# Will this change to a Trainium2 kernel pass its check?

The kernel runs 3 model parts in a row (pe, gru, lumina) on the 8 cores of one Trainium2 chip. It is written with Tile and Bass and kept as a source tree under src/, which a build step joins into one file. The check builds it, runs it in the instruction-level simulator with the race detector on, and compares the outputs with a reference. The source before the change passes.

## The change

~~~diff
--- a/src/common/exchange.py
+++ b/src/common/exchange.py
@@ -13,11 +13,4 @@
         body()
         n = cc.remote_dma_broadcast_einops(recv, send, remote_sem=cc.sems[0], repeat=pattern)
         return cc.wait_inc(cc.sems[0], n, acquire=[recv], block_collective=hold)
-def publish(tc, sends, wholes, stream="outputs", body=nothing):
-    with tc.collective(replica_groups=ALL, shared_outs=wholes, sems=1, stream=stream) as cc:
-        body()
-        n = 0
-        for recv, send, pattern, sizes in sends:
-            n += cc.remote_dma_broadcast_einops(recv, send, remote_sem=cc.sems[0], repeat=pattern, sizes=sizes)
-        cc.wait_inc(cc.sems[0], n, acquire=wholes)
 
--- a/src/common/first.py
+++ b/src/common/first.py
@@ -1,15 +1,16 @@
 from concourse import mybir
 from concourse.libnrt import get_dma_mask_from_physical, logical_to_physical_core_id
 from concourse.replica_groups import CoreAddress
-from src.common.exchange import ALL
+from src.common.exchange import ALL, nothing
 CORES, NODE = 8, 128
 def route(core):
     rank = core % CORES
     there = logical_to_physical_core_id(core - rank, 0)
     return rank, CoreAddress.from_physical(there), get_dma_mask_from_physical(logical_to_physical_core_id(core, 0), there)
-def to_first(tc, sends, wholes, stream):
+def to_first(tc, sends, wholes, stream, body=nothing):
     total = len(sends) * sum(bin(route(core)[2]).count("1") for core in range(CORES))
     with tc.collective(replica_groups=ALL, shared_outs=wholes, sems=1, stream=stream) as cc:
+        body()
         for arm in tc.SwitchCoreId([mybir.EngineType.Pool], n=NODE):
             rank, first, mask = route(arm.logical)
             for place, source in sends:
--- a/src/lumina/out.py
+++ b/src/lumina/out.py
@@ -1,8 +1,11 @@
-from src.common import exchange
 from src.lumina import config as c
-def send(tc, t, body):
-    sends = [(t["lout"][:, :, c.W * g : c.W * g + c.W], t["ly"][32 * g : 32 * g + 32, :], "R (n i) f -> S (R i) n f", {"n": 2}) for g in range(4)]
-    exchange.publish(tc, sends, [t["lout"][:, :, :]], None, body)
+def sends(t):
+    out = []
+    for g in range(4):
+        for n in range(2):
+            place = lambda rank, n=n, g=g: t["lout"][16 * rank : 16 * rank + 16, n, c.W * g : c.W * g + c.W]
+            out.append((place, t["ly"][32 * g + 16 * n : 32 * g + 16 * n + 16, :]))
+    return out
 def store(nc, t, out, here):
     rows = out.rearrange("(n p) d -> p n d", n=2)
     nc.sync.dma_start(out=rows[:, 0, :], in_=t["lout"][:, 0, :], cond=here[0])
--- a/src/schedule.py
+++ b/src/schedule.py
@@ -58,6 +58,6 @@
         order.behind(tc, store, arrived, "output stores run beside lumina's MLP, not beside its exchanges")
     sections.feed_forward(tc, a, t, k, stream, tk)
     exchange.scatter(tc, [(t["lpr"][:, u, :], t[f"lps{u}"][:, :]) for u in range(2)], "R (S i) f -> S (R i) f")
-    l_out.send(tc, t, lambda: sections.finish(tc, a, t, k))
+    to_first(tc, l_out.sends(t), [t["lout"][:, :, :]], "y2", lambda: sections.finish(tc, a, t, k))
     l_out.store(nc, t, outs[2], (pid == 0, pid_act == 0))
 
~~~

## Review

The diff replaces exchange.publish for lumina's last output with to_first on stream "y2", and passes a body and lambda places. The question is which lines of src/ define or call to_first, publish, l_out, and name the tiles lout and ly, and where "y2" is used.

~~~text
$ grep -rnE 'to_first|publish|l_out|"lout"|"ly"|y2|nothing' src
src/pe/front.py:11:LATE = (("V4", "", ""), ("Q2", "V4", ""), ("", "Q2", "y2"), ("y2 q2", "", ""), ("", "y2", "q2"))
src/schedule.py:4:from src.common.first import to_first
src/schedule.py:12:from src.lumina import out as l_out
src/schedule.py:45:    to_first(tc, pe_out.sends_g(t, y0[0]), [y0[0][:, :]], "y0")
src/schedule.py:49:    to_first(tc, pe_out.sends_e(t, y0[1]) + gru_out.sends(t, y1), [y0[1][:, :], y1[:, :]], "y1")
src/schedule.py:61:    l_out.send(tc, t, lambda: sections.finish(tc, a, t, k))
src/schedule.py:62:    l_out.store(nc, t, outs[2], (pid == 0, pid_act == 0))
src/common/first.py:10:def to_first(tc, sends, wholes, stream):
src/common/exchange.py:2:def nothing():
src/common/exchange.py:4:def scatter(tc, pairs, pattern="R p S f -> S p R f", body=nothing):
src/common/exchange.py:11:def gather(tc, recv, send, pattern="R p f -> S p R f", hold=False, body=nothing):
src/common/exchange.py:16:def publish(tc, sends, wholes, stream="outputs", body=nothing):
src/lumina/sections.py:87:        close(nc, a, s, done, "dve pe", [(s.y, ["ly"])])
src/lumina/mlp.py:49:    s.y.up(v.tensor_tensor(out=t["ly"][:, :], in0=t["lxm"][:, :], in1=t["lt32"][:, :], op=ALU.add))
src/lumina/plan.py:70:    "lout": ("B", 55296, (128, 2, 1536), BF),
src/lumina/plan.py:71:    "ly": ("B", 64512, (128, 384), BF),
src/lumina/out.py:4:    sends = [(t["lout"][:, :, c.W * g : c.W * g + c.W], t["ly"][32 * g : 32 * g + 32, :], "R (n i) f -> S (R i) n f", {"n": 2}) for g in range(4)]
src/lumina/out.py:5:    exchange.publish(tc, sends, [t["lout"][:, :, :]], None, body)
src/lumina/out.py:8:    nc.sync.dma_start(out=rows[:, 0, :], in_=t["lout"][:, 0, :], cond=here[0])
src/lumina/out.py:9:    nc.scalar.dma_start(out=rows[:, 1, :], in_=t["lout"][:, 1, :], cond=here[1])
~~~

The grep showed to_first defined at src/common/first.py:10 and used with streams "y0" and "y1" at src/schedule.py:45 and 49, while publish has a single caller at src/lumina/out.py:5. From the hunk in src/schedule.py, the question is what order of collectives, streams and stores surrounds line 61, and whether lumina's output stores were guarded to core 0 alone.

~~~text
$ cat -n src/schedule.py | sed -n '1,63p'
1	from src.common import exchange, order
2	from src.common.arena import Arena
3	from src.common.consts import Consts
4	from src.common.first import to_first
5	from src.common.sems import Sems
6	from src.common.stream import Stream
7	from src.gru import out as gru_out
8	from src.gru import section as gru_section
9	from src.gru.plan import PLAN as GRU_PLAN
10	from src.lumina import attention_true_max as l_true_max
11	from src.lumina import mod, sections
12	from src.lumina import out as l_out
13	from src.lumina.plan import EARLY as LUMINA_EARLY
14	from src.lumina.plan import PLAN as LUMINA_PLAN
15	from src.pe import attention_true_max, back, front, load, mlp_section
16	from src.pe import out as pe_out
17	from src.pe.plan import PLAN as PE_PLAN
18	def run(tc, ins, outs):
19	    nc = tc.nc
20	    Sems.start()
21	    a = Arena(nc)
22	    k = Consts(tc, a)
23	    t = a.place(PE_PLAN)
24	    a.place(LUMINA_EARLY)
25	    a.place(GRU_PLAN)
26	    a.place(LUMINA_PLAN)
27	    nc.vector.memset(t["ones"][:, :], 1.0)
28	    nc.vector.memset(t["V"][:, :, 64:128], 1.0)
29	    k.early(nc)
30	    k.sums(nc)
31	    stream = Stream(tc)
32	    def before_mix():
33	        tk = front.section(tc, a, t, k, ins, stream)
34	        tc.no_sync_barrier()
35	        load.own_rows(nc, t, ins, nc.gpsimd.partition_id())
36	        attention_true_max.again(tc, a, t, k)
37	        return tk
38	    tk = exchange.scatter(tc, [(t["recv_g"][:, :, :], t["send_g"][:, :, :]), (t["recv_e"][:, :, :], t["send_e"][:, :, :])], body=before_mix)
39	    back.section(tc, a, t, k, ins, stream, tk)
40	    every = mod.gather(tc, t)
41	    mlp_section.section(tc, a, t, k, ins, stream, tk, every)
42	    tc.no_sync_barrier()
43	    pid, pid_act = nc.sync.partition_id(), nc.scalar.partition_id()
44	    y0, y1 = pe_out.buffers(nc), gru_out.buffer(nc)
45	    to_first(tc, pe_out.sends_g(t, y0[0]), [y0[0][:, :]], "y0")
46	    exchange.gather(tc, t["hn_all"][:, :, :, :], t["hn_own"][:, :, :], "R p q i -> S p R q i", hold=True,
47	                    body=lambda: gru_section.section(tc, a, t, k, ins, stream, tk, every))
48	    tc.no_sync_barrier()
49	    to_first(tc, pe_out.sends_e(t, y0[1]) + gru_out.sends(t, y1), [y0[1][:, :], y1[:, :]], "y1")
50	    flag = l_true_max.load_flag(nc, t)
51	    def before_heads():
52	        sections.attend(tc, a, t, k, stream, tk)
53	        l_true_max.again(tc, a, t, k, flag)
54	    exchange.scatter(tc, [(t["lrecv"][:, :, :, :], t["lsend"][:, :, :, :])], "R p n S i -> S p n R i", before_heads)
55	    sections.project(tc, a, t, k, stream, tk)
56	    arrived = exchange.gather(tc, t["lh2_all"][:, :, :, :], t["lh2_own"][:, :, :], "R p q i -> S p R q i")
57	    for store in (*pe_out.store(nc, y0, outs[0], pid == 0), nc.sync.dma_start(out=outs[1][:, :], in_=y1[:, :], cond=pid == 0)):
58	        order.behind(tc, store, arrived, "output stores run beside lumina's MLP, not beside its exchanges")
59	    sections.feed_forward(tc, a, t, k, stream, tk)
60	    exchange.scatter(tc, [(t["lpr"][:, u, :], t[f"lps{u}"][:, :]) for u in range(2)], "R (S i) f -> S (R i) f")
61	    l_out.send(tc, t, lambda: sections.finish(tc, a, t, k))
62	    l_out.store(nc, t, outs[2], (pid == 0, pid_act == 0))
~~~

Lines 60 to 62 of src/schedule.py show a scatter, the send with sections.finish as body, then stores with conditions pid == 0 and pid_act == 0, so readers of lout are conditioned on core 0. From the to_first hunk, the question is how lines 10 on count the increments, pick places per core, and on which engine the sends and wait sit.

~~~text
$ cat -n src/common/first.py | sed -n '1,40p'
1	from concourse import mybir
2	from concourse.libnrt import get_dma_mask_from_physical, logical_to_physical_core_id
3	from concourse.replica_groups import CoreAddress
4	from src.common.exchange import ALL
5	CORES, NODE = 8, 128
6	def route(core):
7	    rank = core % CORES
8	    there = logical_to_physical_core_id(core - rank, 0)
9	    return rank, CoreAddress.from_physical(there), get_dma_mask_from_physical(logical_to_physical_core_id(core, 0), there)
10	def to_first(tc, sends, wholes, stream):
11	    total = len(sends) * sum(bin(route(core)[2]).count("1") for core in range(CORES))
12	    with tc.collective(replica_groups=ALL, shared_outs=wholes, sems=1, stream=stream) as cc:
13	        for arm in tc.SwitchCoreId([mybir.EngineType.Pool], n=NODE):
14	            rank, first, mask = route(arm.logical)
15	            for place, source in sends:
16	                cc.remote_dma(place(rank), source, remote_sem=cc.sems[0], pid=first.pnc, routing_id=first.rid, dma_engine_mask=mask)
17	            if rank == 0:
18	                cc.wait_inc(cc.sems[0], total, acquire=wholes)
~~~

From the exchange hunk, the question is how scatter and gather open their collectives, which stream they name, and what publish did about body and wait before the change.

~~~text
$ cat -n src/common/exchange.py | sed -n '1,26p'
1	ALL = [list(range(8))]
2	def nothing():
3	    return None
4	def scatter(tc, pairs, pattern="R p S f -> S p R f", body=nothing):
5	    with tc.collective(replica_groups=ALL, shared_outs=[r for r, _ in pairs], sems=len(pairs)) as cc:
6	        made = body()
7	        for (recv, send), sem in zip(pairs, cc.sems):
8	            n = cc.remote_dma_broadcast_einops(recv, send, remote_sem=sem, rearrange=pattern)
9	            cc.wait_inc(sem, n, acquire=[recv])
10	    return made
11	def gather(tc, recv, send, pattern="R p f -> S p R f", hold=False, body=nothing):
12	    with tc.collective(replica_groups=ALL, shared_outs=[recv], sems=1) as cc:
13	        body()
14	        n = cc.remote_dma_broadcast_einops(recv, send, remote_sem=cc.sems[0], repeat=pattern)
15	        return cc.wait_inc(cc.sems[0], n, acquire=[recv], block_collective=hold)
16	def publish(tc, sends, wholes, stream="outputs", body=nothing):
17	    with tc.collective(replica_groups=ALL, shared_outs=wholes, sems=1, stream=stream) as cc:
18	        body()
19	        n = 0
20	        for recv, send, pattern, sizes in sends:
21	            n += cc.remote_dma_broadcast_einops(recv, send, remote_sem=cc.sems[0], repeat=pattern, sizes=sizes)
22	        cc.wait_inc(cc.sems[0], n, acquire=wholes)
~~~

src/common/first.py:13-18 issue remote_dma per core under a Pool switch, with a single wait in the arm for rank 0; src/common/exchange.py:4-15 pass no stream, and publish was called with None. The stream moves from None to "y2". The question is where lib/concourse handles stream, shared_outs and block_collective in a collective.

~~~text
$ grep -rnE 'def collective\b|block_collective|shared_outs|collective_stream|stream: |stream=' lib/concourse
(library or docs, not printed)
~~~

Those 40 of 129 lines pointed mostly to lib/concourse/kernels, with stream=0 defaults at lib/concourse/tile_rust.pyi:119 and 141, and did not reach the definition that gives streams their ordering. The question is what docs/ says about collective streams, shared outs, and readiness of a peer's memory.

~~~text
$ grep -rnE 'shared_outs|collective stream|stream=|same stream|each stream|block_collective|other stream|streams' docs
(library or docs, not printed)
~~~

docs/trainium-docs/programming-models/02-tile.md:87 stands among the rules on pool reuse: it ranks writes by other cores with the users of a tile that Tile does not see, and asks that the signal which permits them name the tile, for instance through shared_outs; no docs line found there explains collective streams. Hazards named: peers writing lout before former users of its bytes finish, sources mismatched with places, a count reached early, and Pool blocking. From the grep hit at src/lumina/plan.py:70-71, the question is which tiles share lout's bytes.

~~~text
$ cat -n src/lumina/plan.py | sed -n '18,76p'
18	    "lbias": ("D", 3904, (128, 16), F32),
19	    "lgv": ("D", 3968, (128, 4), F32),
20	    "lraw": ("D", 4000, (128, 12), F32),
21	    "lmv": ("D", 4064, (128, 4), F32),
22	    "lbv": ("D", 64512, (1, 192), BF),
23	    "lgp": ("D", 64256, (1, 128), BF),
24	    "lgs": ("D", 3008, (1, 4), BF),
25	    "lsb": ("D", 2944, (128, 4), F32),
26	    "lflag": ("D", 2976, (1, 1), I32),
27	    "lwqkv": ("D", 31744, (128, 6, 576), BF),
28	}
29	PLAN = {
30	    "lw_oa": ("A", 0, (128, 8, 1536), BF),
31	    "lw_ob": ("A", 24576, (128, 4, 1536), BF),
32	    "lw_gate": ("A", 36864, (128, 12, 512), BF),
33	    "lw_up": ("A", 49152, (128, 12, 512), BF),
34	    "lw_down": ("C", 0, (128, 4, 1536), BF),
35	    "mod2": ("D", 4096, (128, 384), F32),
36	    "mod3": ("D", 5632, (128, 384), F32),
37	    "mod4": ("D", 7168, (128, 384), F32),
38	    "mod5": ("D", 8704, (128, 384), F32),
39	    "lt32": ("D", 10240, (128, 384), F32),
40	    "lxm": ("D", 11776, (128, 384), F32),
41	    "lh1": ("D", 13312, (128, 384), BF),
42	    "hn_own": ("B", 0, (128, 6, 32), BF),
43	    "hn_all": ("C", 12288, (128, 8, 6, 32), BF),
44	    "hn2": ("B", 3456, (128, 6, 256), BF),
45	    "lqg": ("B", 6528, (128, 3, 256), BF),
46	    "lsq": ("B", 8064, (128, 3, 256), BF),
47	    "lq0": ("B", 9600, (128, 3, 256), BF),
48	    "lrs": ("B", 11136, (128, 3, 256), BF),
49	    "ltmp": ("B", 12672, (128, 3, 256), BF),
50	    "lrope": ("B", 14208, (128, 3, 256), BF),
51	    "lk2": ("B", 15744, (64, 256), BF),
52	    "lV": ("B", 16256, (128, 2, 320), BF),
53	    "lP": ("B", 17536, (128, 3, 2, 256), BF),
54	    "lln": ("B", 59392, (128, 768), F32),
55	    "lnmx": ("B", 20640, (128, 4), BF),
56	    "lnmT": ("B", 20672, (128, 256), BF),
57	    "lrc": ("B", 21696, (128, 3, 256), F32),
58	    "lsend": ("B", 24768, (128, 2, 8, 32), BF),
59	    "lrecv": ("B", 25792, (128, 2, 8, 32), BF),
60	    "lrb": ("B", 26816, (128, 4, 32), BF),
61	    "lmodh": ("B", 27648, (128, 384), F32),
62	    "lh2": ("B", 29184, (128, 384), BF),
63	    "lh2_own": ("B", 29952, (128, 12, 32), BF),
64	    "lh2_all": ("B", 30720, (128, 8, 12, 32), BF),
65	    "lsg": ("B", 36864, (128, 4, 256), F32),
66	    "lhid": ("B", 40960, (128, 4, 256), BF),
67	    "lps0": ("B", 43008, (128, 1536), BF),
68	    "lps1": ("B", 46080, (128, 1536), BF),
69	    "lpr": ("B", 49152, (128, 2, 1536), BF),
70	    "lout": ("B", 55296, (128, 2, 1536), BF),
71	    "ly": ("B", 64512, (128, 384), BF),
72	}
~~~

Lines 54 and 70 show lln at B 59392 (768 F32, ending 62464) overlapping lout at B 55296 (3072 BF, ending 61440), while ly begins at 64512. Peers' writes into lout must follow core 0's lln users. From tc.collective in src/common/first.py:12, the question is where lib/concourse defines it and builds its handshake per stream.

~~~text
$ grep -rnE '^    def collective\(|def replica_group_handshake|class \w*Collective\w*(Ctx|Context|Scope|Builder)|_stream_(sems|state|last)|per stream|same stream|(one|a|its|each|different|other) `?stream`?'"'"'?s? (collective|handshake|order)' lib/concourse
(library or docs, not printed)
~~~

The grep pointed to lib/concourse/tile.py:603 for TileCollectiveContext and lib/concourse/tile.py:2266 for collective, with text about interleaving streams at line 2357. Following that result, the question is what a stream of its own orders and what shared_outs releases.

~~~text
$ cat -n lib/concourse/tile.py | sed -n '2266,2345p'
(library or docs, not printed)
~~~

lib/concourse/tile.py:2266-2345 showed that, on the same replica groups, a further stream adds a barrier semaphore set of its own (two with alternate_barrier_sems), and that the slots asked for by sems come from one ring of the context. Following line 2345, the question is when a ring slot may be reused and what a distinct stream stops ordering.

~~~text
$ cat -n lib/concourse/tile.py | sed -n '2346,2425p'
(library or docs, not printed)
~~~

lib/concourse/tile.py:2346-2425 showed a barrier whose first step carries the shared outputs (on HBM pairs the second), a ready signal that waits out the arrivals announced so far on its own slots and on those of the previous collective with its key, save what that collective settled, and a body whose first operation awaits the last step; y2 occurs once as a stream. From the grep hit src/lumina/sections.py:87, the question is which engines finish occupies and how it announces ly before the sends.

~~~text
$ cat -n src/lumina/sections.py | sed -n '38,96p'
38	        qkv.turn(nc, a, t, s, (2,))
39	        attention.divide(nc, a, t, s)
40	        close(nc, a, s, done, "dve act pe", [(s.sd, ["lsend"])])
41	def project(tc, a, t, k, stream, tk):
42	    nc = tc.nc
43	    s = Sems(tc, "lo", own="ho fin", pe="pj fm ht", dve="rb m4 xt xm st fi fo hs hr", pool="rv rp")
44	    done = {}
45	    a.used.clear()
46	    with tc.tile_critical(name="lumina_projection", done=done):
47	        proj.pair_up(nc, t, s)
48	        proj.project(nc, a, t, s, stream, tk)
49	        proj.add(nc, a, t, s, stream, tk)
50	        ln.stats(nc, t, s, t["lxm"][:, :])
51	        ln.mix(nc, a, t, k, s, 2)
52	        ln.unmix(nc, a, t, s, 2)
53	        ln.rstd(nc, t, k, s)
54	        ln.normalize_second(nc, t, s)
55	        ln.transpose(nc, a, t, k, s, t["lh2"], 4, 3)
56	        ln.store(nc, a, t, s, t["lh2_own"][:, :, :], 4, 3)
57	        warm(nc, a, t, 20)
58	        close(nc, a, s, done, "dve pe pool", [(s.ho, ["lh2_own"])])
59	def feed_forward(tc, a, t, k, stream, tk):
60	    nc = tc.nc
61	    s = Sems(tc, "lm", own="s0 s1 fin", pe="pg pd", act="sg", dve="hd")
62	    done = {}
63	    a.used.clear()
64	    with tc.tile_critical(name="lumina_mlp", done=done):
65	        for m in range(4):
66	            mlp.hidden(nc, a, t, s, stream, tk, m)
67	            mlp.silu(nc, a, t, s, m)
68	            mlp.multiply(nc, a, t, s, m)
69	        for i in range(3):
70	            mlp.down(nc, a, t, s, stream, tk, i, range(3))
71	        for i in range(3):
72	            mlp.down(nc, a, t, s, stream, tk, i, (3,))
73	        for i in range(3, 6):
74	            mlp.down(nc, a, t, s, stream, tk, i)
75	        for i in range(6):
76	            mlp.store(nc, a, t, s, i)
77	        warm(nc, a, t, 10)
78	        close(nc, a, s, done, "dve act pe", [(s.s0, ["lps0"]), (s.s1, ["lps1"])])
79	def finish(tc, a, t, k):
80	    nc = tc.nc
81	    s = Sems(tc, "lf", own="y fin", pe="pr", dve="yt")
82	    done = {}
83	    a.used.clear()
84	    with tc.tile_critical(name="lumina_sum", done=done):
85	        mlp.reduce(nc, a, t, k, s)
86	        mlp.finish(nc, a, t, s)
87	        close(nc, a, s, done, "dve pe", [(s.y, ["ly"])])
~~~

src/lumina/sections.py:79-87 showed finish closing with engines "dve pe" and s.y paired with ly, without naming Pool. Open: the arms of cores 1 to 7 now hold no wait_inc in lumina's last exchange. From the earlier grep hit lib/concourse/open_sends.py:656, the question is what is refused around that line and whether it concerns such sends.

~~~text
$ cat -n lib/concourse/open_sends.py | sed -n '606,680p'
(library or docs, not printed)
~~~

lib/concourse/open_sends.py:621-660 showed a refusal of a ring reset while a send that counts on its own local_sem may still be using the rings, unless a GpSimd wait for its count lies on all paths; its message adds that a reset also comes before the first send in or behind a branch or loop that sends; src/common/first.py:16 passes remote_sem alone, so whether it applies stays open. Layout, count and release of lout point towards a pass. The question is whether the simulated kernel agrees.

## Verdict

1. The change replaces broadcasts of ly by sends to core 0 in a Pool switch, on stream "y2" instead of None, with finish still ahead of the sends.
2. Layout: the old pattern maps ly row 32g+16n+i of rank R to lout row 16R+i, half n, block g; the new slices do the same. Closed.
3. Readers: schedule.py:62 conditions both stores on core 0, whose arm holds the wait acquiring lout (first.py:17-18). Closed.
4. Count: len(sends) times the summed mask bits (first.py:11) on a slot of this collective; by the comment at tile.py:2422-2424 the ready signal waits out the arrivals announced so far on its own slots and on those of the previous collective with its key, save what that collective settled. Likely closed; the slot ring was not read.
5. Memory: lln, B 59392 to 62464, overlaps lout, B 55296 to 61440. The collective now names stream "y2" instead of None, but shared_outs still lists lout. Sends also need ly, made by finish after the line 60 scatter; src/lumina/mlp.py's reduce was not read, so that lpr feeds ly is likely. Likely closed.
6. Blocking: "y2" is used by one collective, so no repeated barrier; finish closes on "dve pe". Likely no cycle.
7. The risk that weighs most: a ring reset ahead of the branch while line 60's sends are open, without the hold=True of line 46 (open_sends.py:649-660). It concerns sends with their own local_sem; y0 and y1 at lines 45 and 49 also send inside a Pool switch, in a source that passes. Open, weighed as unlikely to fire.

Forecast: passes.

## The check

~~~text
tile_stack_pe_gru_lumina.py: 49 modules, 2157 lines
Relative error of output 0 in the simulator: 3.133e-03
Relative error of output 1 in the simulator: 4.551e-03
Relative error of output 2 in the simulator: 4.994e-03
1 passed
~~~

## What the pass rests on

The answer is that the kernel passes, with output 2 at a relative error of 4.994e-03. The order that safety likely rests on most is core 0's wait in src/common/first.py, which acquires lout ahead of the two stores. From that line's wait_inc, the question is where lib/concourse/tile.py defines it and handles acquire.

~~~text
$ grep -rnE 'def wait_inc|acquire' lib/concourse/tile.py
(library or docs, not printed)
~~~

The grep pointed to wait_inc at lib/concourse/tile.py:727, with acquire described at lines 739 to 755 and passed on at line 800. The question is whether an empty acquire is accepted there, and what then still waits for the arrivals besides later accesses to the acquired buffers.

~~~text
$ cat -n lib/concourse/tile.py | sed -n '727,806p'
(library or docs, not printed)
~~~

lib/concourse/tile.py:727-806 showed that on this core any subsequent access, read or write, to a buffer which the peers wrote and acquire names waits for the arrivals, that a dependent behind a join of arms waits for the largest count that any arm announced on the slot, and that a wait which executes may go without a buffer; whether one that executes nothing may do so is not said there. An empty acquire is therefore avoided. The question is whether the scalar store fails once half 1 of lout is left out of acquire.

Core 0's wait_inc in the Pool arm acquires the whole of lout; the stores after the switch thereby wait for the arrivals from eight cores. The patch acquires half 0 alone for stream "y2", so the scalar queue's store of lout[:, 1, :] (src/lumina/out.py) likely no longer waits, while the sync queue's store of half 0 still does. Half 1 begins at B 55296 + 1536 * 2 = 58368, so it overlaps lln at B 59392. The store should read bytes that the peers have not written yet.

~~~diff
--- a/src/common/first.py
+++ b/src/common/first.py
@@ -16,5 +16,5 @@
             for place, source in sends:
                 cc.remote_dma(place(rank), source, remote_sem=cc.sems[0], pid=first.pnc, routing_id=first.rid, dma_engine_mask=mask)
             if rank == 0:
-                cc.wait_inc(cc.sems[0], total, acquire=wholes)
+                cc.wait_inc(cc.sems[0], total, acquire=[w[:, 0, :] for w in wholes] if stream == "y2" else wholes)
 
~~~

The check should fail in the run with a bad read: the scalar store of lout half 1 on core 0 likely finds bytes unwritten or last written through lln. A data race report is the second likeliest message.

~~~text
tile_stack_pe_gru_lumina.py: 49 modules, 2157 lines
E   concourse.bass_interp.WorkerFailure: Worker process crashed during simulation: 1 (exit code 1)
E   Worker 1 raised RuntimeError: Attempt to read data for sbuf tensor timed_kernel/lout_259 (id: 165) accessed memory that's potentially conflicting with
E     - timed_kernel/gw_o_195 (debug: Some(OpDebugInfo(OpDebugInfoData { op_name: None, tensorizer_id: None, filename: Some("tile_stack_pe_gru_lumina.py"), lineno: Some(36), bass_funcname: Some("common_arena__Arena.place"), kernel_name: Some("test_tile_stack_pe_gru_lumina:timed_kernel"), 
E     - timed_kernel/lln_243 (debug: Some(OpDebugInfo(OpDebugInfoData { op_name: None, tensorizer_id: None, filename: Some("tile_stack_pe_gru_lumina.py"), lineno: Some(36), bass_funcname: Some("common_arena__Arena.place"), kernel_name: Some("test_tile_stack_pe_gru_lumina:timed_kernel"), 
E    [len(self.mem_ids) = 166]
E   caused by RuntimeError: in instruction I-6150: OpDebugInfo(OpDebugInfoData { op_name: None, tensorizer_id: None, filename: Some("tile_stack_pe_gru_lumina.py"), lineno: Some(1303), bass_funcname: Some("lumina_out__store"), kernel_name: Some("test_tile_stack_pe_gru_lumina:timed_kernel"), 
1 failed
~~~

## Why

In src/common/first.py every core sends pieces of `ly` into core 0's `lout`, and the rank 0 arm's `wait_inc` acquires the whole of `lout`; the two stores in src/lumina/out.py, conditioned on core 0, are traced after it. This version passed. With half 1 left out of `acquire`, worker 1, core 0, failed in `lumina_out__store`: its read of `lout` met bytes potentially conflicting with `gw_o` and `lln`. In src/lumina/plan.py `lln` begins at B 59392, inside half 1 (from 58368), so the conflict with `lln` points to the scalar queue's store running ahead of the peers' arrivals. The runs do not isolate stream "y2", `total` or ring resets. Before the change and in the version that passed, the wait acquired the whole of `lout`, which two stores read half by half; acquiring half 0 alone failed.

Read before the verdict: src/schedule.py:1-63, src/common/first.py:1-40, src/common/exchange.py:1-26, src/lumina/plan.py:18-76, lib/concourse/tile.py:2266-2345, lib/concourse/tile.py:2346-2425, src/lumina/sections.py:38-96, lib/concourse/open_sends.py:606-680.
